# Will this change to a Trainium2 kernel pass its check?

The kernel runs 3 model parts in a row (w2v, aftf, olmo1) on the 8 cores of one Trainium2 chip. It is written with Tile and Bass and kept as a source tree under src/, which a build step joins into one file. The check builds it, runs it in the instruction-level simulator with the race detector on, and compares the outputs with a reference. The source before the change passes.

## The change

~~~diff
--- a/src/aftf/groups.py
+++ b/src/aftf/groups.py
@@ -1,8 +1,11 @@
 from types import SimpleNamespace
 from src.aftf.config import BA, BM, BUP, EPS, GA, GM, MINE
-ENTER = SimpleNamespace(T=MINE, z="zg2", h="x1_s", vec="vec2", gain=GA, bias=BA, bank=0)
-GROUP = SimpleNamespace(
-    T=MINE, mix="mix2_d", w="wo2", x="xC", z="zg2", h="h2_s", scratch="stg2", row=1, vec="vec2", gain=GM, bias=BM, eps=EPS, after="bd2", bank=0,
-    hd="h2_d", wup="wup2", hid="hid2", bup=BUP, wdn="wdn2", ps="p2_s", pd="p2_d", y="y2", all="y2_all",
-)
+ENTER = SimpleNamespace(T=MINE, at=0, z="zg2", h="x1_s", vec="vec2", gain=GA, bias=BA, bank=0)
+PROJECT = SimpleNamespace(T=MINE, mix="mix2_d", w="wo2", x="xC", z="zg2", scratch="stg2", row=1, eps=EPS, after="bd2", bank=0)
+def stripe(h):
+    return SimpleNamespace(
+        T=32, at=32 * h, z="zg2", h=f"h2_s{h}", vec="vec2", gain=GM, bias=BM, bank=2 * h, hd=f"h2_d{h}", wup="wup2", hid=f"hid2_{h}", bup=BUP,
+        wdn="wdn2", ps=f"p2_{h}_s", pd=f"p2_{h}_d", x="xC", y="y2",
+    )
+STRIPES = (stripe(0), stripe(1))
 
--- a/src/aftf/plan.py
+++ b/src/aftf/plan.py
@@ -20,12 +20,12 @@
     "mix2_s": (119 * KB, (128, 8, 64), BF16, 10, 12),
     "mix2_d": (120 * KB, (128, 8, 64), BF16, 10, 12),
     "xC": (110 * KB, (64, 1024), F32, 8, 15),
-    "zg2": (116 * KB, (64, 1024), BF16, 8, 15),
-    "h2_s": (124 * KB + 512, (128, 8, 64), BF16, 12, 14),
-    "h2_d": (127 * KB, (128, 8, 512), BF16, 12, 14),
-    "hid2": (155 * KB, (128, 4, 512), BF16, 14, 14),
-    "p2_s": (165 * KB, (128, 8, 512), BF16, 14, 15),
-    "p2_d": (173 * KB, (128, 8, 512), BF16, 14, 15),
+    "zg2": (205 * KB, (64, 1024), BF16, 8, 15),
+    **{f"h2_s{h}": (124 * KB + 512 + 512 * h, (128, 8, 32), BF16, 12, 14) for h in range(2)},
+    **{f"h2_d{h}": ((127 + 4 * h) * KB, (128, 8, 256), BF16, 10, 14) for h in range(2)},
+    **{f"hid2_{h}": ((155 + 2 * h) * KB, (128, 4, 256), BF16, 14, 14) for h in range(2)},
+    **{f"p2_{h}_s{j}": ((165 + 4 * h + 2 * j) * KB, (128, 8, 128), BF16, 14, 15) for h in range(2) for j in range(2)},
+    **{f"p2_{h}_d{j}": ((173 + 4 * h + 2 * j) * KB, (128, 8, 128), BF16, 10, 15) for h in range(2) for j in range(2)},
     "y2": (193 * KB, (64, 1024), BF16, 15, 17),
     "bo2": (199 * KB, (64, 1024), BF16, 5, 8),
     "bd2": (201 * KB, (64, 1024), BF16, 5, 15),
--- a/src/common/arena.py
+++ b/src/common/arena.py
@@ -1,5 +1,5 @@
 from src.common.types import BF16, F32
-SIZE = 205 * 1024
+SIZE = 207 * 1024
 PAIRS = 4
 def width(shape, dtype):
     n = 4 if dtype == F32 else 2
--- a/src/common/finish.py
+++ b/src/common/finish.py
@@ -2,16 +2,16 @@
 from src.common.types import ALU
 def run(K, p):
     nc, a, T = K.nc, K.A, p.T
-    pd, x, y = a[p.pd], a[p.x], a[p.y]
+    x, y, rows = a[p.x], a[p.y], slice(p.at, p.at + T)
     with section(K, "finish_" + p.y) as s:
         for half in range(2):
             ps, cols = a.bank(p.bank + half), slice(512 * half, 512 * half + 512)
+            pd = a[f"{p.pd}{half}"]
             for j in range(4):
                 for r in range(8):
-                    c = T * (4 * half + j)
-                    mm = nc.tensor.matmul(ps[0:T, 128 * j : 128 * j + 128], lhsT=pd[:, r, c : c + T], rhs=a["ident"][:, :], start=r == 0, stop=r == 7)
+                    mm = nc.tensor.matmul(ps[rows, 128 * j : 128 * j + 128], lhsT=pd[:, r, T * j : T * j + T], rhs=a["ident"][:, :], start=r == 0, stop=r == 7)
             s.dve.wait(s.pe.tick(mm))
-            s.dve.tick(nc.vector.tensor_tensor(out=y[:, cols], in0=x[:, cols], in1=ps[0:T, :], op=ALU.add))
-        s.last(s.pe, pd, a["ident"])
+            s.dve.tick(nc.vector.tensor_tensor(out=y[rows, cols], in0=x[rows, cols], in1=ps[rows, :], op=ALU.add))
+            s.last(s.pe, pd, a["ident"])
         s.last(s.dve, x, y, a.pair[p.bank // 2])
 
--- a/src/common/mlp.py
+++ b/src/common/mlp.py
@@ -24,11 +24,13 @@
                 mm = nc.tensor.matmul(ps, lhsT=w[:, k, 128 * j : 128 * j + 128], rhs=cols, start=k == 0, stop=k == 7)
             s.act.wait(s.pe.tick(mm))
             b, out = a[p.vec][:, p.bup + j : p.bup + j + 1], hid[:, j, r0 * T : r0 * T + nr * T]
+            s.last(s.pe, h, w)
+            s.last(s.act, hid, a[p.vec], a.pair[3])
             banks.give(s.act.tick(nc.scalar.activation(out=out, in_=ps, func=ACTF.Gelu_apprx_tanh, bias=b)))
             yield
 def down(K, s, p, banks, tiles):
     nc, a, T = K.nc, K.A, p.T
-    w, hid, out = a[p.wdn], a[p.hid], a[p.ps]
+    w, hid = a[p.wdn], a[p.hid]
     s.pe.wait(*banks.emptied[-1:])
     for j in tiles:
         for r0, nr in chunks(T):
@@ -37,22 +39,21 @@
                 mm = nc.tensor.matmul(ps, lhsT=w[:, k, 128 * j : 128 * j + 128], rhs=hid[:, k, r0 * T : r0 * T + nr * T], start=k == 0, stop=k == 3)
             e, copy = ((s.dve, nc.vector.tensor_copy), (s.act, nc.scalar.copy))[banks.i % 2]
             e.wait(s.pe.tick(mm))
-            banks.give(e.tick(copy(out[:, r0 : r0 + nr, T * j : T * j + T], ps.rearrange("p (s t) -> p s t", t=T))))
+            out = a[f"{p.ps}{j // 4}"]
+            s.last(s.pe, w, hid)
+            s.last(e, out, a.pair[3])
+            banks.give(e.tick(copy(out[:, r0 : r0 + nr, T * (j % 4) : T * (j % 4) + T], ps.rearrange("p (s t) -> p s t", t=T))))
             yield
 def run(K, p, ups=(), downs=(), beside=None, loads=()):
     a = K.A
     with section(K, f"mlp_{p.hid}_{len(ups)}{len(downs)}") as s:
-        banks, other = Banks(K, s), beside and beside(K, s)
-        for n, steps in ((2, up(K, s, p, banks, ups)), (1, down(K, s, p, banks, downs))):
-            for i, _ in enumerate(steps):
+        banks = Banks(K, s)
+        if beside:
+            beside.into(s)
+        for other, steps in ((None, up(K, s, p, banks, ups)), (beside, down(K, s, p, banks, downs))):
+            for _ in steps:
                 if banks.i == 1:
                     K.stream.put(K, s, loads, (s.pe, 1))
-                for _ in range(n if other else 0):
+                if other:
                     other.step()
-        if other:
-            other.close()
-        s.last(s.pe, *([a[p.hd], a[p.wup]] if ups else []), *([a[p.wdn]] if downs else []), a[p.hid])
-        s.last(s.act, a[p.hid], *([a[p.vec]] if ups else []), a.pair[3], *([a[p.ps]] if downs else []))
-        if downs:
-            s.last(s.dve, a[p.ps], a.pair[3])
 
--- a/src/common/project.py
+++ b/src/common/project.py
@@ -26,8 +26,8 @@
     z, h, vec, ps = a[p.z], a[p.h], a[p.vec], a.half(p.bank + 2)
     with section(K, "columns_" + p.h) as s:
         for k in range(8):
-            x = z[0:T, :].rearrange("p (f k) -> p f k", k=8)[:, :, k]
-            step = nc.tensor.transpose(ps[:, T * k : T * k + T], x, a["ident"][0:T, 0:T])
+            x = z[p.at : p.at + T, :].rearrange("p (f k) -> p f k", k=8)[:, :, k]
+            step = nc.tensor.transpose(ps[:, T * k : T * k + T], x, a["ident"][p.at : p.at + T, p.at : p.at + T])
         s.dve.wait(s.pe.tick(step))
         for k in range(8):
             s1, s2 = vec[:, p.gain + k : p.gain + k + 1], vec[:, p.bias + k : p.bias + k + 1]
--- a/src/common/section.py
+++ b/src/common/section.py
@@ -3,30 +3,31 @@
 def whole(t):
     return t[tuple(slice(None) for _ in t.shape)]
 class Clock:
-    def __init__(self, engine, sem):
-        self.engine, self.sem, self.n, self.seen = engine, sem, 0, {}
+    def __init__(self, section, engine, sem):
+        self.section, self.engine, self.sem, self.n, self.seen = section, engine, sem, 0, {}
     def tick(self, step):
         step.then_inc(self.sem, 1)
         self.n += 1
         return self, self.n
     def wait(self, *marks):
         for clock, n in marks:
-            if self.seen.get(clock, 0) < n:
+            if clock.section is self.section and self.seen.get(clock, 0) < n:
                 self.seen[clock] = n
                 self.engine.wait_ge(clock.sem, n)
 class Section:
     def __init__(self, nc, sems, done):
-        self.done, self.at_end, self.loads = done, [], {}
-        self.sp = Clock(nc.sync, None)
-        self.clocks = [Clock(getattr(nc, e), s) for e, s in zip(ENGINES, sems)]
+        self.done, self.at_end, self.loads = done, {}, {}
+        self.sp = Clock(self, nc.sync, None)
+        self.clocks = [Clock(self, getattr(nc, e), sem) for e, sem in zip(ENGINES, sems)]
         self.pe, self.act, self.dve, self.pool = self.clocks
     def free(self, mark, *tensors):
         self.done.setdefault((mark[0].sem, mark[1]), []).extend(map(whole, tensors))
     def last(self, clock, *tensors):
-        self.at_end.append((clock, tensors))
+        for t in tensors:
+            self.at_end[clock, t.name] = t
     def close(self):
-        for clock, tensors in self.at_end:
-            self.free((clock, clock.n), *tensors)
+        for (clock, _), t in self.at_end.items():
+            self.free((clock, clock.n), t)
         for c in self.clocks:
             if c.n:
                 self.done.setdefault((c.sem, c.n), [])
--- a/src/olmo1/plan.py
+++ b/src/olmo1/plan.py
@@ -7,7 +7,7 @@
     **{f"upw{i}": (GATE_AT[i] * KB + 8 * KB, (128, 2, 8, 256), BF16, (8, 9, 12, 13)[i], 16) for i in range(4)},
     **{f"dn{i}": (DOWN_AT[i] * KB, (128, 8, 2, 256), BF16, (15, 15, 14, 14)[i], 17) for i in range(4)},
     "z3_s": (67 * KB, (128, 16, 32), BF16, 15, 16),
-    "z3_d": (135 * KB, (128, 8, 512), BF16, 15, 16),
+    "z3_d": (135 * KB, (128, 8, 512), BF16, 11, 16),
     "sel": (42 * KB, (32, 224), BF16, 14, 17),
     "sel_f": (43 * KB, (32, 224), F32, 14, 14),
     "res3": (20 * KB, (32, 8, 256), BF16, 16, 17),
@@ -16,7 +16,7 @@
     "sg0": (178 * KB, (128, 256), F32, 16, 16),
     "sg1": (179 * KB, (128, 256), F32, 16, 16),
     "y3": (177 * KB, (128, 2, 256), BF16, 17, 17),
-    "y2c": (151 * KB, (32, 8, 256), BF16, 15, 17),
+    "y2c": (16 * KB, (32, 8, 256), BF16, 15, 17),
     "vec3": (197 * KB + 320, (128, 16), F32, 0, 15),
     "vec3_b": (197 * KB + 384, (128, 16), BF16, 0, 5),
 }
--- a/src/schedule.py
+++ b/src/schedule.py
@@ -22,11 +22,12 @@
             stages(K)
 def stages(K):
     a, load_ = K.A, K.stream.issue
-    A, B, C = GROUP["A"], GROUP["B"], aftf_groups.GROUP
+    A, B, (C, D) = GROUP["A"], GROUP["B"], aftf_groups.STRIPES
     load_(K, "first", load.first(K))
     load.vectors(K)
+    load.biases(K)
     consts.make(K)
-    with exchange.round_of(K, 8, "h0_d0", "h0_d1", "mixA_d", "mixB_d", "hA_d", "hB_d", "pA_d", "x1_d"):
+    with exchange.round_of(K, 9, "h0_d0", "h0_d1", "mixA_d", "mixB_d", "hA_d", "hB_d", "pA_d0", "pA_d1", "x1_d"):
         w2v_enter.run(K, 0)
         load.cast(K)
         for b in range(2):
@@ -34,59 +35,76 @@
             gather_rows(K, f"h0_d{b}", f"h0_s{b}")
             if b == 0:
                 w2v_enter.run(K, 1)
+        load.residual(K)
         qkv.run(K, 0)
         qkv.run(K, 1, load.second(K) + aftf_load.early(K))
-        load.biases(K)
-        load.residual(K)
-        attend.run(K, w2v.A, (0, 1))
+        both = attend.Attend(K, (w2v.A, w2v.B))
+        attend.steps(K, both, 12)
         scatter(K, "mixA_d", "mixA_s")
         aftf_load.vectors(K)
         olmo1_load.vectors(K)
         aftf_load.biases(K)
+        attend.steps(K, both, 3)
         project.run(K, A)
+        attend.steps(K, both, 2)
         project.columns(K, A)
         gather_rows(K, "hA_d", "hA_s")
-        mlp.run(K, A, range(4), range(8), beside=lambda K, s: attend.Attend(K, s, w2v.B, (0, 1)))
-        scatter(K, "pA_d", "pA_s")
+        attend.steps(K, both, 4)
+        mlp.run(K, A, range(4))
+        mlp.run(K, A, downs=range(4), beside=both)
+        scatter(K, "pA_d0", "pA_s0")
+        mlp.run(K, A, downs=range(4, 8))
+        scatter(K, "pA_d1", "pA_s1")
         scatter(K, "mixB_d", "mixB_s")
         near.run(K)
+        finish.run(K, A)
+        enter.run(K, a["yA"])
+        load_(K, "olmo1_0", olmo1_load.gate_up(K, 0))
         project.run(K, B)
-        finish.run(K, A)
-        load_(K, "aftf_late", aftf_load.late(K) + olmo1_load.gate_up(K, 0))
-        enter.run(K, a["yA"])
+        project.columns(K, aftf_groups.ENTER)
+        gather_rows(K, "x1_d", "x1_s")
         project.columns(K, B)
         gather_rows(K, "hB_d", "hB_s")
-        project.columns(K, aftf_groups.ENTER)
-        gather_rows(K, "x1_d", "x1_s")
+        load_(K, "aftf_late", aftf_load.late(K))
+    mix.run(K)
     mlp.run(K, B, range(4), loads=olmo1_load.gate_up(K, 1))
-    with exchange.round_of(K, 5, "y0_root", "mix2_d", "h2_d", "p2_d", "pB_d"):
-        mix.run(K)
+    with exchange.round_of(K, 11, "y0_root", "mix2_d", "h2_d0", "h2_d1", "p2_0_d0", "p2_0_d1", "p2_1_d0", "p2_1_d1", "pB_d0", "pB_d1", "z3_d"):
         scatter(K, "mix2_d", "mix2_s")
-        stores.send_stripes(K, a["y0_root"], w2v.A.stripes, a["yA"])
-        mlp.run(K, B, downs=(0, 1, 2, 3, 4))
-        project.run(K, C)
-        mlp.run(K, B, downs=(5, 6))
-        project.columns(K, C)
-        gather_rows(K, "h2_d", "h2_s")
-        mlp.run(K, B, downs=(7,))
-        scatter(K, "pB_d", "pB_s")
-        mlp.run(K, C, range(4), range(8), loads=olmo1_load.gate_up(K, 2) + olmo1_load.gate_up(K, 3))
-        scatter(K, "p2_d", "p2_s")
-    with exchange.round_of(K, 3, "y0_root", "y1_root", "z3_d"):
-        finish.run(K, B)
-        load_(K, "olmo1_4", olmo1_load.down(K, 0) + olmo1_load.down(K, 1) + olmo1_load.down(K, 2) + olmo1_load.down(K, 3))
+        mlp.run(K, B, downs=(0, 1, 2, 3))
+        project.run(K, aftf_groups.PROJECT)
+        mlp.run(K, B, downs=(4, 5))
+        for p in (C, D):
+            project.columns(K, p)
+            gather_rows(K, p.hd, p.h)
+        mlp.run(K, B, downs=(6, 7))
+        mlp.run(K, C, range(4), range(4), loads=olmo1_load.gate_up(K, 2) + olmo1_load.gate_up(K, 3))
+        scatter(K, "p2_0_d0", "p2_0_s0")
+        mlp.run(K, C, downs=range(4, 8))
+        scatter(K, "p2_0_d1", "p2_0_s1")
+        mlp.run(K, D, range(4))
         finish.run(K, C)
         olmo1_enter.run(K, a["y2"])
+        mlp.run(K, D, downs=range(2))
         olmo1_enter.columns(K)
         exchange.gather(K, a["z3_d"][:, :, :], a["z3_s"][:, :, :].rearrange("p c t -> p (c t)"))
-        stores.send_stripes(K, a["y0_root"], w2v.B.stripes, a["yB"])
-        stores.send_stripes(K, a["y1_root"], ((0, 1), (256, 1)), a["y2"])
-    down.selector(K)
-    with exchange.round_of(K, 6, "res3", "hid3_d0", "hid3_d1", "hid3_d2", "hid3_d3", "y2_root"):
+        scatter(K, "pB_d0", "pB_s0")
+        scatter(K, "pB_d1", "pB_s1")
+        mlp.run(K, D, downs=range(2, 8))
+        scatter(K, "p2_1_d0", "p2_1_s0")
+        scatter(K, "p2_1_d1", "p2_1_s1")
+        stores.send_stripes(K, a["y0_root"], w2v.A.stripes, a["yA"])
+    with exchange.round_of(K, 8, "y0_root", "y1_root", "res3", "hid3_d0", "hid3_d1", "hid3_d2", "hid3_d3", "y2_root"):
+        finish.run(K, B)
+        finish.run(K, D)
         scatter(K, "res3", "y2c")
+        down.selector(K)
+        load_(K, "olmo1_4", olmo1_load.down(K, 0) + olmo1_load.down(K, 1) + olmo1_load.down(K, 2) + olmo1_load.down(K, 3))
         for q in range(4):
             gateup.quarter(K, q)
             exchange.gather(K, a[f"hid3_d{q}"][:, :, :], a[f"hid3_s{q}"][:, :, :].rearrange("p j t -> p (j t)"))
+            if q == 0:
+                stores.send_stripes(K, a["y0_root"], w2v.B.stripes, a["yB"])
+                stores.send_stripes(K, a["y1_root"], ((0, 1), (256, 1)), a["y2"])
         stores.store(K, 0, a["y0_root"])
         stores.store(K, 1, a["y1_root"])
         down.run(K)
--- a/src/w2v/attend.py
+++ b/src/w2v/attend.py
@@ -3,7 +3,7 @@
 from src.w2v.config import BLOCK
 def units(g, b):
     q0, n = g.spans[b]
-    return [(b, e, q0 + 128 * i, 128 * i) for i in range(n // 128) for e in range(2)] + [(b, None, q0 + n - 64, n - 64)]
+    return [(g, b, e, q0 + 128 * i, 128 * i) for i in range(n // 128) for e in range(2)] + [(g, b, None, q0 + n - 64, n - 64)]
 def pieces(g, b):
     q, end = g.spans[b][0], sum(g.spans[b])
     while q < end:
@@ -11,84 +11,89 @@
         yield q - g.spans[b][0], q // 256, q % 256 // 32, (stop - q) // 32
         q = stop
 class Attend:
-    def __init__(self, K, s, g, blocks):
-        self.K, self.s, self.g, self.blocks, self.i = K, s, g, blocks, 0
-        self.todo = [u for b in blocks for u in units(g, b)]
-        self.ends = {sum(u[0] <= b for u in self.todo): b for b in blocks}
+    def __init__(self, K, groups):
+        self.K, self.s, self.i = K, None, 0
+        self.todo = [u for g in groups for b in range(2) for u in units(g, b)]
         self.exps, self.scaled, self.flipped, self.copied, self.mixed = [], [], [], [], []
+    def into(self, s):
+        self.s = s
+        return self
+    def ends(self, i):
+        return 0 <= i < len(self.todo) and (i + 1 == len(self.todo) or self.todo[i + 1][:2] != self.todo[i][:2])
     def step(self):
-        K, s, g, i, n, copied = self.K, self.s, self.g, self.i, len(self.todo), self.copied
+        K, s, i, n = self.K, self.s, self.i, len(self.todo)
         if i < n:
-            self.exps.append(weigh(K, s, g, self.todo[i], i, self.exps[i - 2 : i - 1], self.flipped[i - 4 : i - 3]))
+            self.exps.append(weigh(K, s, self.todo[i], i, self.exps[-2:-1], self.flipped[i - 4 : i - 3]))
         if 0 <= i - 1 < n:
             self.scaled.append(scale(K, s, i - 1, self.exps[i - 1]))
         if 0 <= i - 4 < n:
-            copied.append(copy(K, s, self.todo[i - 4], i - 4, self.flipped[i - 4]))
+            self.copied.append(copy(K, s, self.todo[i - 4], i - 4, self.flipped[i - 4]))
         if 0 <= i - 3 < n:
-            self.flipped.append(flip(K, s, i - 3, self.scaled[i - 3], copied[-1:]))
-        if i - 4 in self.ends:
-            self.mixed.append(mix(K, s, g, self.ends[i - 4], copied[i - 6 : i - 4], self.mixed[-1:]))
+            self.flipped.append(flip(K, s, i - 3, self.scaled[i - 3], self.copied[-1:]))
+        if self.ends(i - 4):
+            self.mixed.append(mix(K, s, *self.todo[i - 4][:2], self.copied[-2:], self.mixed[-1:]))
         self.i += 1
-        return self.i < n + 5
-    def close(self):
-        while self.step():
-            pass
-        s, g, a, blocks = self.s, self.g, self.K.A, self.blocks
-        s.last(s.pe, a["q" + g.name], a["kT"], a["v"], a["ident"], *(a[f"p{i}"] for i in range(4)), *(a[f"pT{2 * b + e}"] for b in blocks for e in range(2)))
-        s.last(s.dve, a[f"mix{g.name}_s"], a["att1"], a.pair[2])
-        s.last(s.act, a.pair[0], a.pair[1], a.pair[2])
-def weigh(K, s, g, unit, i, pair_free, p_free):
+def weigh(K, s, unit, i, pair_free, p_free):
     nc, a = K.nc, K.A
-    b, e, q0, _ = unit
-    q, kT, ps, p, st = a["q" + g.name], a["kT"], a.pair[i % 2], a[f"p{i % 4}"], a["att1"][:, i, :]
+    g, b, e, q0, _ = unit
+    q, kT, pair, p, att = a["q" + g.name], a["kT"], a.pair[i % 2], a[f"p{i % 4}"], a["att1"]
+    st = att[:, i, :]
     s.pe.wait(*pair_free)
     for half in range(2):
         c = BLOCK * b + 320 * half
         for e1 in (0, 1) if e is None else (e,):
             rows = slice(64 * e1, 64 * e1 + 64)
-            out, cols = (ps[rows, half, 0:320], slice(q0, q0 + 64)) if e is None else (ps[:, half, 0:320], slice(q0, q0 + 128))
+            out, cols = (pair[rows, half, 0:320], slice(q0, q0 + 64)) if e is None else (pair[:, half, 0:320], slice(q0, q0 + 128))
             step = nc.tensor.matmul(out, lhsT=q[rows, cols], rhs=kT[rows, c : c + 320], start=True, stop=True)
     s.dve.wait(s.pe.tick(step))
-    top = s.dve.tick(nc.vector.tensor_reduce(out=st[:, 0:1], in_=ps[:, :, 0:320], axis=AX.XY, op=ALU.max, negate=True))
+    top = s.dve.tick(nc.vector.tensor_reduce(out=st[:, 0:1], in_=pair[:, :, 0:320], axis=AX.XY, op=ALU.max, negate=True))
     s.act.wait(top, *p_free)
     out = p[:, :].rearrange("p (h c) -> p h c", h=2)
-    return s.act.tick(nc.scalar.activation(out=out, in_=ps[:, :, 0:320], func=ACTF.Exp, bias=st[:, 0:1], scale=1.0, accum_out=st[:, 1:2]))
+    s.last(s.pe, q, kT)
+    s.last(s.act, pair, att, p)
+    return s.act.tick(nc.scalar.activation(out=out, in_=pair[:, :, 0:320], func=ACTF.Exp, bias=st[:, 0:1], scale=1.0, accum_out=st[:, 1:2]))
 def scale(K, s, i, ready):
-    nc, p, st = K.nc, K.A[f"p{i % 4}"], K.A["att1"][:, i, :]
+    nc, p, att = K.nc, K.A[f"p{i % 4}"], K.A["att1"]
+    st = att[:, i, :]
     s.dve.wait(ready)
     s.dve.wait(s.dve.tick(nc.vector.reciprocal(st[:, 2:3], st[:, 1:2])))
+    s.last(s.dve, p, att)
     return s.dve.tick(nc.vector.tensor_scalar(out=p[:, :], in0=p[:, :], scalar1=st[:, 2:3], scalar2=None, op0=ALU.mult))
 def flip(K, s, i, ready, bank_free):
     nc, p, ps = K.nc, K.A[f"p{i % 4}"], K.A.half(4)
     s.pe.wait(ready, *bank_free)
     for r in range(5):
         step = nc.tensor.transpose(ps[:, 128 * r : 128 * r + 128], p[:, 128 * r : 128 * r + 128], K.A["ident"][:, :])
+    s.last(s.pe, p, K.A["ident"], K.A.pair[2])
     return s.pe.tick(step)
 def copy(K, s, unit, i, ready):
     nc, a = K.nc, K.A
-    b, e, _, c = unit
+    _, b, e, _, c = unit
     cols = a.half(4)[:, 0:640].rearrange("p (r t) -> p r t", r=5)
     clock, put = (s.dve, nc.vector.tensor_copy) if i % 4 == 3 else (s.act, nc.scalar.copy)
     clock.wait(ready)
-    if e is None:
-        put(a[f"pT{2 * b}"][:, :, c : c + 64], cols[:, :, 0:64])
-        return clock.tick(put(a[f"pT{2 * b + 1}"][:, :, c : c + 64], cols[:, :, 64:128]))
-    return clock.tick(put(a[f"pT{2 * b + e}"][:, :, c : c + 128], cols))
+    for e1 in (0, 1) if e is None else (e,):
+        pT, n = a[f"pT{2 * b + e1}"], 64 if e is None else 128
+        step = put(pT[:, :, c : c + n], cols[:, :, 64 * e1 : 64 * e1 + 64] if e is None else cols)
+        s.last(clock, pT, a.pair[2])
+    return clock.tick(step)
 def mix(K, s, g, b, ready, bank_free):
     nc, a, n = K.nc, K.A, g.spans[b][1]
-    out = a.bank(5)[:, 0:n]
+    out, mixed = a.bank(5)[:, 0:n], a[f"mix{g.name}_s"]
     s.pe.wait(*ready, *bank_free)
     for r in range(5):
         for e in range(2):
-            rows = slice(64 * e, 64 * e + 64)
-            step = nc.tensor.matmul(out[rows, :], lhsT=a["v"][:, 5 * b + r, rows], rhs=a[f"pT{2 * b + e}"][:, r, 0:n], start=r == 0, stop=r == 4)
+            rows, pT = slice(64 * e, 64 * e + 64), a[f"pT{2 * b + e}"]
+            step = nc.tensor.matmul(out[rows, :], lhsT=a["v"][:, 5 * b + r, rows], rhs=pT[:, r, 0:n], start=r == 0, stop=r == 4)
+            s.last(s.pe, pT, a["v"])
     s.dve.wait(s.pe.tick(step))
     for c, h, s0, ns in pieces(g, b):
-        dst = a[f"mix{g.name}_s"][:, s0 : s0 + ns, 32 * h : 32 * h + 32]
-        src = out[:, c : c + 32 * ns].rearrange("p (s i) -> p s i", i=32)
-        step = nc.vector.tensor_copy(dst, src)
+        step = nc.vector.tensor_copy(mixed[:, s0 : s0 + ns, 32 * h : 32 * h + 32], out[:, c : c + 32 * ns].rearrange("p (s i) -> p s i", i=32))
+    s.last(s.dve, mixed, a.pair[2])
     return s.dve.tick(step)
-def run(K, g, blocks):
-    with section(K, f"attend{g.name}{blocks[0]}") as s:
-        Attend(K, s, g, blocks).close()
+def steps(K, attend, n):
+    with section(K, f"attend{attend.i}") as s:
+        attend.into(s)
+        for _ in range(n):
+            attend.step()
 
--- a/src/w2v/enter.py
+++ b/src/w2v/enter.py
@@ -3,7 +3,7 @@
 from src.common.section import section
 from src.w2v.config import EPS
 from src.w2v.load import BA, GA
-COLUMNS = [SimpleNamespace(T=80, z=f"xe{b}", h=f"h0_s{b}", vec="vec1", gain=GA, bias=BA, bank=2 * b) for b in range(2)]
+COLUMNS = [SimpleNamespace(T=80, at=0, z=f"xe{b}", h=f"h0_s{b}", vec="vec1", gain=GA, bias=BA, bank=2 * b) for b in range(2)]
 def run(K, b):
     nc, a = K.nc, K.A
     x, sc = a[f"xe{b}"], a["st1"][0:80, b, :]
--- a/src/w2v/groups.py
+++ b/src/w2v/groups.py
@@ -5,7 +5,7 @@
     n = g.name
     return SimpleNamespace(
         T=g.mine, mix=f"mix{n}_d", w="wo1", x="x" + n, z="zg", h=f"h{n}_s", scratch="stg1", row="AB".index(n), vec="vec1", gain=GM, bias=BM, eps=EPS,
-        after="bd1", bank=bank, hd=f"h{n}_d", wup="wup1", hid="hid" + n, bup=BUP, wdn="wdn1", ps=f"p{n}_s", pd=f"p{n}_d", y="y" + n, all=f"y{n}_all",
+        after="bd1", bank=bank, hd=f"h{n}_d", wup="wup1", hid="hid" + n, bup=BUP, wdn="wdn1", ps=f"p{n}_s", pd=f"p{n}_d", y="y" + n, at=0,
     )
 GROUP = {"A": names(A, 0), "B": names(B, 0)}
 
--- a/src/w2v/load.py
+++ b/src/w2v/load.py
@@ -9,14 +9,13 @@
         t = K.A[f"xe{b}"]
         out.append((t, t[0:64, :], x[bass.ds(K.rank * 64 + 640 * b, 64), :]))
         out.append((t, t[64:80, :], x[bass.ds(K.rank * 16 + 640 * b + 512, 16), :]))
-    return out + [folded(K, f"w{n}1", "w2v_w_" + n) for n in "kqv"]
-def second(K):
-    rest = []
     for g in (A, B):
         t = K.A[f"x{g.name}b"]
         for h, (start, step) in enumerate(g.stripes):
-            rest.append((t, t[32 * h : 32 * h + 32, :], rows(K.ins["w2v_x"], start, step, K.rank * 32, 32)))
-    return rest + [blocked(K, "wo1", "w2v_w_o"), folded(K, "wup1", "w2v_w_up"), blocked(K, "wdn1", "w2v_w_down")]
+            out.append((t, t[32 * h : 32 * h + 32, :], rows(x, start, step, K.rank * 32, 32)))
+    return out + [folded(K, f"w{n}1", "w2v_w_" + n) for n in "vkq"]
+def second(K):
+    return [blocked(K, "wo1", "w2v_w_o"), folded(K, "wup1", "w2v_w_up"), blocked(K, "wdn1", "w2v_w_down")]
 def vectors(K):
     nc, i, s = K.nc, K.ins, K.A["vec1_b"]
     for name, c, n in (("g_a", GA, 8), ("b_a", BA, 8), ("b_q", BQ, 1), ("b_k", BK, 1), ("b_v", BV, 1), ("g_m", GM, 8), ("b_m", BM, 8)):
@@ -31,5 +30,5 @@
 def residual(K):
     for g in (A, B):
         x = K.A["x" + g.name]
-        K.nc.gpsimd.tensor_tensor(out=x[:, :], in0=K.A[f"x{g.name}b"][:, :], in1=K.A["bo1"][0 : g.mine, :], op=ALU.add)
+        K.nc.vector.tensor_tensor(out=x[:, :], in0=K.A[f"x{g.name}b"][:, :], in1=K.A["bo1"][0 : g.mine, :], op=ALU.add)
 
--- a/src/w2v/plan.py
+++ b/src/w2v/plan.py
@@ -34,10 +34,10 @@
     "hB_d": (143 * KB, (128, 8, 768), BF16, 0, 9),
     "hidA": (155 * KB, (128, 4, 512), BF16, 6, 6),
     "hidB": (159 * KB, (128, 4, 768), BF16, 9, 11),
-    "pA_s": (165 * KB, (128, 8, 512), BF16, 6, 8),
-    "pA_d": (173 * KB, (128, 8, 512), BF16, 0, 8),
-    "pB_s": (181 * KB, (128, 8, 768), BF16, 11, 13),
-    "pB_d": (143 * KB, (128, 8, 768), BF16, 11, 13),
+    **{f"pA_s{h}": (165 * KB + 4096 * h, (128, 8, 256), BF16, 6, 8) for h in range(2)},
+    **{f"pA_d{h}": (173 * KB + 4096 * h, (128, 8, 256), BF16, 0, 8) for h in range(2)},
+    **{f"pB_s{h}": (181 * KB + 6144 * h, (128, 8, 384), BF16, 11, 13) for h in range(2)},
+    **{f"pB_d{h}": (143 * KB + 6144 * h, (128, 8, 384), BF16, 11, 13) for h in range(2)},
     "yA": (193 * KB, (64, 1024), BF16, 8, 10),
     "yB": (195 * KB, (96, 1024), BF16, 13, 14),
     "vec1_b": (199 * KB, (128, 40), BF16, 0, 0),
~~~

## Review

Nothing has been printed yet beyond the change itself, which re-cuts the second MLP into two stripes, re-orders the schedule and moves several tiles. What order of stages, section brackets and rounds does src/schedule.py set before the change?

~~~text
$ cat -n src/schedule.py | sed -n '1,80p'
1	from src.aftf import enter, mix, near
2	from src.aftf import groups as aftf_groups
3	from src.aftf import load as aftf_load
4	from src.aftf import plan as aftf_plan
5	from src.common import arena, consts, exchange, finish, mlp, project, stores
6	from src.common.context import Kernel
7	from src.olmo1 import down, gateup
8	from src.olmo1 import enter as olmo1_enter
9	from src.olmo1 import load as olmo1_load
10	from src.olmo1 import plan as olmo1_plan
11	from src.w2v import attend, load, qkv
12	from src.w2v import enter as w2v_enter
13	from src.w2v import config as w2v
14	from src.w2v import plan as w2v_plan
15	from src.w2v.groups import GROUP
16	PLAN = {**consts.PLAN, **w2v_plan.PLAN, **aftf_plan.PLAN, **olmo1_plan.PLAN}
17	def run(tc, ins, outs):
18	    nc = tc.nc
19	    with nc.sbuf_tensor("arena", [128, arena.SIZE // 4], arena.F32) as slab:
20	        K = Kernel(tc, ins, outs, arena.Arena(nc, slab, PLAN))
21	        with tc.manual_schedule():
22	            stages(K)
23	def stages(K):
24	    a, load_ = K.A, K.stream.issue
25	    A, B, C = GROUP["A"], GROUP["B"], aftf_groups.GROUP
26	    load_(K, "first", load.first(K))
27	    load.vectors(K)
28	    consts.make(K)
29	    with exchange.round_of(K, 8, "h0_d0", "h0_d1", "mixA_d", "mixB_d", "hA_d", "hB_d", "pA_d", "x1_d"):
30	        w2v_enter.run(K, 0)
31	        load.cast(K)
32	        for b in range(2):
33	            project.columns(K, w2v_enter.COLUMNS[b])
34	            gather_rows(K, f"h0_d{b}", f"h0_s{b}")
35	            if b == 0:
36	                w2v_enter.run(K, 1)
37	        qkv.run(K, 0)
38	        qkv.run(K, 1, load.second(K) + aftf_load.early(K))
39	        load.biases(K)
40	        load.residual(K)
41	        attend.run(K, w2v.A, (0, 1))
42	        scatter(K, "mixA_d", "mixA_s")
43	        aftf_load.vectors(K)
44	        olmo1_load.vectors(K)
45	        aftf_load.biases(K)
46	        project.run(K, A)
47	        project.columns(K, A)
48	        gather_rows(K, "hA_d", "hA_s")
49	        mlp.run(K, A, range(4), range(8), beside=lambda K, s: attend.Attend(K, s, w2v.B, (0, 1)))
50	        scatter(K, "pA_d", "pA_s")
51	        scatter(K, "mixB_d", "mixB_s")
52	        near.run(K)
53	        project.run(K, B)
54	        finish.run(K, A)
55	        load_(K, "aftf_late", aftf_load.late(K) + olmo1_load.gate_up(K, 0))
56	        enter.run(K, a["yA"])
57	        project.columns(K, B)
58	        gather_rows(K, "hB_d", "hB_s")
59	        project.columns(K, aftf_groups.ENTER)
60	        gather_rows(K, "x1_d", "x1_s")
61	    mlp.run(K, B, range(4), loads=olmo1_load.gate_up(K, 1))
62	    with exchange.round_of(K, 5, "y0_root", "mix2_d", "h2_d", "p2_d", "pB_d"):
63	        mix.run(K)
64	        scatter(K, "mix2_d", "mix2_s")
65	        stores.send_stripes(K, a["y0_root"], w2v.A.stripes, a["yA"])
66	        mlp.run(K, B, downs=(0, 1, 2, 3, 4))
67	        project.run(K, C)
68	        mlp.run(K, B, downs=(5, 6))
69	        project.columns(K, C)
70	        gather_rows(K, "h2_d", "h2_s")
71	        mlp.run(K, B, downs=(7,))
72	        scatter(K, "pB_d", "pB_s")
73	        mlp.run(K, C, range(4), range(8), loads=olmo1_load.gate_up(K, 2) + olmo1_load.gate_up(K, 3))
74	        scatter(K, "p2_d", "p2_s")
75	    with exchange.round_of(K, 3, "y0_root", "y1_root", "z3_d"):
76	        finish.run(K, B)
77	        load_(K, "olmo1_4", olmo1_load.down(K, 0) + olmo1_load.down(K, 1) + olmo1_load.down(K, 2) + olmo1_load.down(K, 3))
78	        finish.run(K, C)
79	        olmo1_enter.run(K, a["y2"])
80	        olmo1_enter.columns(K)
~~~

The schedule lines import exchange from src.common and open each round with exchange.round_of. How do the rounds, receive buffers and semaphores of src/common/exchange.py work, and what do the count arguments of round_of mean?

~~~text
$ cat -n src/common/exchange.py | sed -n '1,37p'
1	from contextlib import contextmanager
2	from concourse import mybir
3	from concourse.replica_groups import get_cc_xor_peer_info
4	from src.common.section import whole
5	from src.common.types import CORES, GROUPS
6	@contextmanager
7	def round_of(K, transfers, *filled):
8	    outs = [whole(K.A[n]) for n in filled]
9	    with K.tc.collective(replica_groups=GROUPS, shared_outs=outs, sems=transfers) as cc:
10	        K.round = (cc, iter(cc.sems))
11	        yield
12	        assert next(K.round[1], None) is None, "the round has transfers left"
13	def send(K, dst, src, **how):
14	    cc, sems = K.round
15	    arrived = next(sems)
16	    with K.nc.named_scope("send_" + src.tensor.name):
17	        inc = cc.remote_dma_broadcast_einops(dst, src, remote_sem=arrived, **how)
18	        cc.wait_inc(arrived, inc, acquire=[dst])
19	def gather(K, dst, src):
20	    send(K, dst, src, repeat="R p c -> S p R c")
21	def scatter(K, dst, src):
22	    send(K, dst, src, rearrange="R p S c -> S p R c")
23	def to_root(K, dst, parts):
24	    cc, sems = K.round
25	    arrived = next(sems)
26	    for place, src in parts(0):
27	        K.nc.gpsimd.dma_start(out=place, in_=src)
28	    for arm in K.tc.SwitchCoreId([mybir.EngineType.Pool], n=128):
29	        rank = arm.logical % CORES
30	        if rank:
31	            peer = get_cc_xor_peer_info(arm.logical, rank)
32	            for place, src in parts(rank):
33	                cc.remote_dma(place, src, remote_sem=arrived, pid=peer.peer_pid, routing_id=peer.peer_routing_id, dma_engine_mask=peer.peer_dma_mask)
34	        else:
35	            masks = [get_cc_xor_peer_info(arm.logical + r, r).peer_dma_mask for r in range(1, CORES)]
36	            cc.wait_entry_barrier(synchronizes=[whole(dst)])
37	            cc.wait_inc(arrived, len(parts(0)) * sum(m.bit_count() for m in masks), acquire=[whole(dst)])
~~~

The change edits src/common/section.py, which was not printed whole. How does src/common/section.py hand out semaphores, waits and the marks that free a tensor?

~~~text
$ cat -n src/common/section.py | sed -n '1,39p'
1	from contextlib import contextmanager
2	ENGINES = ("tensor", "scalar", "vector", "gpsimd")
3	def whole(t):
4	    return t[tuple(slice(None) for _ in t.shape)]
5	class Clock:
6	    def __init__(self, engine, sem):
7	        self.engine, self.sem, self.n, self.seen = engine, sem, 0, {}
8	    def tick(self, step):
9	        step.then_inc(self.sem, 1)
10	        self.n += 1
11	        return self, self.n
12	    def wait(self, *marks):
13	        for clock, n in marks:
14	            if self.seen.get(clock, 0) < n:
15	                self.seen[clock] = n
16	                self.engine.wait_ge(clock.sem, n)
17	class Section:
18	    def __init__(self, nc, sems, done):
19	        self.done, self.at_end, self.loads = done, [], {}
20	        self.sp = Clock(nc.sync, None)
21	        self.clocks = [Clock(getattr(nc, e), s) for e, s in zip(ENGINES, sems)]
22	        self.pe, self.act, self.dve, self.pool = self.clocks
23	    def free(self, mark, *tensors):
24	        self.done.setdefault((mark[0].sem, mark[1]), []).extend(map(whole, tensors))
25	    def last(self, clock, *tensors):
26	        self.at_end.append((clock, tensors))
27	    def close(self):
28	        for clock, tensors in self.at_end:
29	            self.free((clock, clock.n), *tensors)
30	        for c in self.clocks:
31	            if c.n:
32	                self.done.setdefault((c.sem, c.n), [])
33	@contextmanager
34	def section(K, name):
35	    done = {}
36	    with K.nc.named_scope(name), K.tc.tile_critical(name=name, done=done):
37	        s = Section(K.nc, K.sems, done)
38	        yield s
39	        s.close()
~~~

The section lines showed one set K.sems shared by all sections, counts that start at 0 in each Section and marks taken at close from clock.n. How does src/common/arena.py place tiles, banks and lifetimes, and which overlap checks does it make?

~~~text
$ cat -n src/common/arena.py | sed -n '1,28p'
1	from src.common.types import BF16, F32
2	SIZE = 205 * 1024
3	PAIRS = 4
4	def width(shape, dtype):
5	    n = 4 if dtype == F32 else 2
6	    for d in shape[1:]:
7	        n *= d
8	    return n
9	def check(plan):
10	    rows = [(o, o + width(s, t), a, b, n) for n, (o, s, t, a, b) in plan.items()]
11	    for i, (lo, hi, a, b, n) in enumerate(rows):
12	        assert hi <= SIZE and lo % 32 == 0, f"{n} ends at {hi}"
13	        for lo2, hi2, a2, b2, n2 in rows[:i]:
14	            assert hi <= lo2 or hi2 <= lo or b < a2 or b2 < a, f"{n} and {n2} share bytes in stages {max(a, a2)}..{min(b, b2)}"
15	class Arena:
16	    def __init__(self, nc, slab, plan):
17	        check(plan)
18	        base = nc.lookup_mloc(slab).addr
19	        self.t = {n: nc.alloc_sbuf_tensor_at(n, list(s), t, offset=base + o) for n, (o, s, t, _, _) in plan.items()}
20	        for name, shape in (("y0_root", [1280, 1024]), ("y1_root", [512, 1024]), ("y2_root", [256, 2048])):
21	            self.t[name] = nc.dram_tensor(name, shape, BF16)
22	        self.pair = [nc.alloc_psum_tensor(f"pair{i}", [128, 2, 512], F32) for i in range(PAIRS)]
23	    def __getitem__(self, name):
24	        return self.t[name]
25	    def bank(self, i):
26	        return self.pair[i // 2][:, i % 2, :]
27	    def half(self, i):
28	        return self.pair[i // 2][:, i % 2, :].bitcast(BF16)
~~~

The earlier results showed the section clock and the round mechanics, while the diff showed only part of the w2v tile offsets. Which offset, shape and lifetime does each w2v tile have in src/w2v/plan.py?

~~~text
$ cat -n src/w2v/plan.py | sed -n '1,51p'
1	from src.common.types import BF16, F32
2	KB = 1024
3	PLAN = {
4	    **{f"xe{b}": ((155 + 2 * b) * KB, (80, 1024), BF16, 0, 0) for b in range(2)},
5	    **{f"h0_s{b}": (159 * KB + 1280 * b, (128, 8, 80), BF16, 0, 1) for b in range(2)},
6	    **{f"h0_d{b}": (10 * KB * b, (128, 8, 640), BF16, 0, 1) for b in range(2)},
7	    "wq1": (121 * KB, (128, 8, 128), BF16, 0, 1),
8	    "wk1": (123 * KB, (128, 8, 128), BF16, 0, 1),
9	    "wv1": (125 * KB, (128, 8, 128), BF16, 0, 1),
10	    "vT": (190 * KB, (128, 640), BF16, 1, 1),
11	    "qA": (46 * KB, (128, 512), BF16, 1, 6),
12	    "qB": (47 * KB, (128, 768), BF16, 1, 6),
13	    "kT": (48 * KB + 512, (128, 1280), BF16, 1, 6),
14	    "v": (51 * KB, (128, 10, 128), BF16, 1, 6),
15	    "p0": (54 * KB, (128, 640), BF16, 2, 6),
16	    "p1": (54 * KB + 1280, (128, 640), BF16, 2, 6),
17	    "p2": (54 * KB + 2560, (128, 640), BF16, 2, 6),
18	    "p3": (54 * KB + 3840, (128, 640), BF16, 2, 6),
19	    **{f"pT{i}": ((0, 181)[i // 2] * KB + 4480 * (i % 2), (128, 5, 448), BF16, 2, 6) for i in range(4)},
20	    "wo1": (70 * KB, (128, 8, 1024), BF16, 0, 7),
21	    "wup1": (86 * KB, (128, 8, 512), BF16, 0, 9),
22	    "wdn1": (94 * KB, (128, 4, 1024), BF16, 0, 11),
23	    "xA": (102 * KB, (64, 1024), F32, 0, 8),
24	    "xB": (106 * KB, (96, 1024), F32, 0, 13),
25	    "xAb": (110 * KB, (64, 1024), BF16, 0, 1),
26	    "xBb": (112 * KB, (96, 1024), BF16, 0, 1),
27	    "mixA_s": (114 * KB, (128, 8, 64), BF16, 2, 4),
28	    "mixA_d": (115 * KB, (128, 8, 64), BF16, 0, 4),
29	    "mixB_s": (116 * KB, (128, 8, 96), BF16, 3, 7),
30	    "mixB_d": (117 * KB + 512, (128, 8, 96), BF16, 0, 7),
31	    "hA_s": (121 * KB, (128, 8, 64), BF16, 4, 6),
32	    "hB_s": (122 * KB, (128, 8, 96), BF16, 7, 9),
33	    "hA_d": (127 * KB, (128, 8, 512), BF16, 0, 6),
34	    "hB_d": (143 * KB, (128, 8, 768), BF16, 0, 9),
35	    "hidA": (155 * KB, (128, 4, 512), BF16, 6, 6),
36	    "hidB": (159 * KB, (128, 4, 768), BF16, 9, 11),
37	    "pA_s": (165 * KB, (128, 8, 512), BF16, 6, 8),
38	    "pA_d": (173 * KB, (128, 8, 512), BF16, 0, 8),
39	    "pB_s": (181 * KB, (128, 8, 768), BF16, 11, 13),
40	    "pB_d": (143 * KB, (128, 8, 768), BF16, 11, 13),
41	    "yA": (193 * KB, (64, 1024), BF16, 8, 10),
42	    "yB": (195 * KB, (96, 1024), BF16, 13, 14),
43	    "vec1_b": (199 * KB, (128, 40), BF16, 0, 0),
44	    "vec1": (197 * KB, (128, 40), F32, 0, 13),
45	    "bo1": (66 * KB, (96, 1024), BF16, 0, 1),
46	    "bd1": (68 * KB, (96, 1024), BF16, 0, 13),
47	    "st1": (62 * KB + 512, (128, 2, 16), F32, 0, 1),
48	    "stg1": (197 * KB + 768, (128, 2, 16), F32, 4, 13),
49	    "att1": (63 * KB, (128, 20, 4), F32, 2, 6),
50	    "zg": (64 * KB, (96, 1024), BF16, 4, 7),
51	}
~~~

The earlier results showed the section clock and the round mechanics, while the diff showed only part of the aftf tile offsets. Which offset, shape and lifetime does each aftf tile have in src/aftf/plan.py?

~~~text
$ cat -n src/aftf/plan.py | sed -n '1,37p'
1	from src.common.types import BF16, F32
2	KB = 1024
3	PLAN = {
4	    "pos": (42 * KB, (128, 4, 512), BF16, 0, 9),
5	    "nearT": (16 * KB, (128, 4, 512), BF16, 6, 10),
6	    "wq2": (22 * KB, (128, 8, 128), BF16, 0, 10),
7	    "wk2": (24 * KB, (128, 8, 128), BF16, 0, 10),
8	    "wv2": (20 * KB, (128, 8, 128), BF16, 0, 10),
9	    "wup2": (26 * KB, (128, 8, 512), BF16, 0, 14),
10	    "wdn2": (34 * KB, (128, 4, 1024), BF16, 0, 14),
11	    "wo2": (70 * KB, (128, 8, 1024), BF16, 8, 12),
12	    "x1_s": (123 * KB + 512, (128, 8, 64), BF16, 8, 10),
13	    "x1_d": (135 * KB, (128, 8, 512), BF16, 0, 10),
14	    "heT": (62 * KB, (128, 512), BF16, 10, 10),
15	    "hvT": (63 * KB, (128, 512), BF16, 10, 10),
16	    "sig": (64 * KB, (128, 512), BF16, 10, 10),
17	    "heN": (65 * KB, (128, 4, 128), BF16, 10, 10),
18	    "hvN": (66 * KB, (128, 4, 128), BF16, 10, 10),
19	    "rden": (114 * KB, (128, 512), F32, 10, 10),
20	    "mix2_s": (119 * KB, (128, 8, 64), BF16, 10, 12),
21	    "mix2_d": (120 * KB, (128, 8, 64), BF16, 10, 12),
22	    "xC": (110 * KB, (64, 1024), F32, 8, 15),
23	    "zg2": (116 * KB, (64, 1024), BF16, 8, 15),
24	    "h2_s": (124 * KB + 512, (128, 8, 64), BF16, 12, 14),
25	    "h2_d": (127 * KB, (128, 8, 512), BF16, 12, 14),
26	    "hid2": (155 * KB, (128, 4, 512), BF16, 14, 14),
27	    "p2_s": (165 * KB, (128, 8, 512), BF16, 14, 15),
28	    "p2_d": (173 * KB, (128, 8, 512), BF16, 14, 15),
29	    "y2": (193 * KB, (64, 1024), BF16, 15, 17),
30	    "bo2": (199 * KB, (64, 1024), BF16, 5, 8),
31	    "bd2": (201 * KB, (64, 1024), BF16, 5, 15),
32	    "vec2": (197 * KB + 160, (128, 40), F32, 0, 15),
33	    "vec2_b": (198 * KB, (128, 40), BF16, 0, 5),
34	    "stg2": (197 * KB + 512, (128, 3, 16), F32, 4, 15),
35	    "negmax": (198 * KB + 512, (128, 8), F32, 5, 10),
36	    "bkrow": (198 * KB + 128, (1, 128), BF16, 0, 10),
37	}
~~~

The exchange lines pass shared_outs and acquire and call wait_entry_barrier, and the section lines open tile_critical with a done dict. What do the docs say about shared outputs, entry barriers and critical sections?

~~~text
$ grep -rnE 'shared_outs|entry.barrier|tile_critical|acquire=' docs
(library or docs, not printed)
~~~

The docs grep pointed to 02-tile.md lines 86 to 89 and 118 to 140 for users outside Tile's view and for critical sections. Which waits does Tile add around such a section with a done dict?

~~~text
$ cat -n docs/trainium-docs/programming-models/02-tile.md | sed -n '76,155p'
(library or docs, not printed)
~~~

The plan files showed yA and y2 at one offset, and whether the library tracks raw addresses or tensor names was not shown. Where does the library check a read of memory that another tensor has since overwritten or that is unwritten?

~~~text
$ grep -rnE 'def alloc_sbuf_tensor_at|another tensor|stale read|uninitiali[sz]ed read|unwritten|overlapping (tensor|alloc)|SBUF_(SIZE|BYTES)|sbuf_size|usable_sbuf' lib/concourse
(library or docs, not printed)
~~~

The grep pointed to bass_interp_rust.pyi line 462 for reads of another tensor's bytes. When exactly does the simulator raise such a read, by tensor name or by byte value?

~~~text
$ cat -n lib/concourse/bass_interp_rust.pyi | sed -n '440,500p'
(library or docs, not printed)
~~~

The schedule lines showed yA sent by stores.send_stripes at line 65 in the old order, while the rows read from the source were not shown. Which rows of the source tile does send_stripes read for each stripe?

~~~text
$ cat -n src/common/stores.py | sed -n '1,11p'
1	from src.common import exchange
2	from src.w2v.config import rows
3	def send_stripes(K, dst, stripes, src):
4	    def parts(rank):
5	        return [(rows(dst, first, step, 32 * rank, 32), src[32 * h : 32 * h + 32, :]) for h, (first, step) in enumerate(stripes)]
6	    exchange.to_root(K, dst, parts)
7	def send_columns(K, dst, src):
8	    exchange.to_root(K, dst, lambda rank: [(dst[:, 256 * rank : 256 * rank + 256].rearrange("(i p) n -> p i n", i=2), src[:, :, :])])
9	def store(K, out, src):
10	    with K.tc.If(K.rank == 0):
11	        K.nc.sync.dma_start(out=K.outs[out][:, :], in_=src[:, :])
~~~

The attend change indexes att1 (20 slots) by one counter across both groups, and the units per group were not shown. Which spans, stripes and block sizes does src/w2v/config.py give to groups A and B?

~~~text
$ cat -n src/w2v/config.py | sed -n '1,22p'
1	from dataclasses import dataclass
2	from concourse import bass
3	D, HEADS, HD, HID = 1024, 16, 64, 4096
4	BLOCK, BLOCKS, TOKENS = 640, 2, 1280
5	EPS = 1e-5
6	@dataclass(frozen=True)
7	class Group:
8	    name: str
9	    stripes: tuple
10	    spans: tuple
11	    @property
12	    def tokens(self):
13	        return 256 * len(self.stripes)
14	    @property
15	    def mine(self):
16	        return 32 * len(self.stripes)
17	A = Group("A", ((1, 2), (513, 2)), ((0, 320), (320, 192)))
18	B = Group("B", ((0, 2), (512, 2), (1024, 1)), ((0, 320), (320, 448)))
19	def rows(ap, first, step, start, n):
20	    if step == 1:
21	        return ap[bass.ds(start + first, n), :]
22	    return ap.rearrange("(n two) d -> n two d", two=2)[bass.ds(start + first // 2, n), first % 2, :]
~~~

The decisive pair is yA and y2, both at 193 KB. Does the late read of yA stop the run?

## Verdict

1. The change moves the send of yA from the start of round 2 to its end, after finish of stripe 0, and leaves both plan lines alone: yA (src/w2v/plan.py line 41) and y2 (src/aftf/plan.py line 29) are (64, 1024) BF16 at 193 KB.
2. Before, schedule line 65 sent yA ahead of line 78, which writes y2. arena.check compares the hand-written stages (8 to 10, 15 to 17), so it still accepts the overlap.
3. Now finish writes y2 rows 0 to 31 first. send_stripes then reads yA rows 0 to 31 (stores.py line 5; exchange.py lines 27 and 33). Those rows then hold bytes of y2. By bass_interp_rust.pyi lines 461 to 463, a read of unwritten bytes or of bytes that another tensor wrote last raises, unless check_uninitialized_reads is off (it is on by default). This fires as a bad read.
4. Attention fits: 8 + 12 units fill the 20 slots of att1.
5. Transfers match: 9, 11 and 8 sends.

Forecast: bad read.

## The check

~~~text
tile_stack_w2v_aftf_olmo1.py: 35 modules, 1036 lines
E   concourse.bass_interp.WorkerFailure: Worker process crashed during simulation: 1 (exit code 1), 2 (exit code 1), 3 (exit code 1), 4 (exit code 1), 5 (exit code 1), 6 (exit code 1), 7 (exit code 1), 8 (exit code 1)
E   Worker 1 raised RuntimeError: Attempt to read data for sbuf tensor timed_kernel/yA_145 (id: 58) accessed memory that's potentially conflicting with
E     - timed_kernel/y2_189 (debug: Some(OpDebugInfo(OpDebugInfoData { op_name: None, tensorizer_id: None, filename: Some("tile_stack_w2v_aftf_olmo1.py"), lineno: Some(377), bass_funcname: Some("common_arena__Arena.__init__"), kernel_name: Some("test_tile_stack_w2v_aftf_olmo1:timed_kernel"), 
E    [len(self.mem_ids) = 140]
E   caused by RuntimeError: in instruction I-2242: OpDebugInfo(OpDebugInfoData { op_name: None, tensorizer_id: None, filename: Some("tile_stack_w2v_aftf_olmo1.py"), lineno: Some(430), bass_funcname: Some("common_exchange__to_root"), kernel_name: Some("test_tile_stack_w2v_aftf_olmo1:timed_kernel"), 
E   (The other workers' errors are in this exception's `raised`, and on stderr.)
1 failed
~~~

## Finding the cause

The run answered yes: worker 1 stopped on a read of yA that conflicts with y2, in to_root. y2 needs 2 KB that nothing uses in stages 15 to 17. In the changed source, which plan lines place tiles between 190 and 207 KB?

~~~text
$ grep -rnE '\((19[0-9]|20[0-9]) \* KB|y2"|bo2"' src
src/olmo1/plan.py:20:    "vec3": (197 * KB + 320, (128, 16), F32, 0, 15),
src/olmo1/plan.py:21:    "vec3_b": (197 * KB + 384, (128, 16), BF16, 0, 5),
src/olmo1/enter.py:27:            step = nc.vector.tensor_copy(a["y2c"][:, 4 * h : 4 * h + 4, :].rearrange("p s n -> p (s n)"), a["y2"][0:32, :])
src/olmo1/enter.py:30:        s.last(s.dve, vec, a["y2"], a["y2c"])
src/schedule.py:86:        olmo1_enter.run(K, a["y2"])
src/schedule.py:107:                stores.send_stripes(K, a["y1_root"], ((0, 1), (256, 1)), a["y2"])
src/common/consts.py:4:    "ident": (203 * KB, (128, 128), BF16, 0, 17),
src/common/consts.py:5:    "power": (203 * KB + 256, (128, 8), F32, 0, 17),
src/common/consts.py:6:    "ones": (204 * KB, (1, 512), BF16, 0, 17),
src/aftf/groups.py:8:        wdn="wdn2", ps=f"p2_{h}_s", pd=f"p2_{h}_d", x="xC", y="y2",
src/aftf/plan.py:23:    "zg2": (205 * KB, (64, 1024), BF16, 8, 15),
src/aftf/plan.py:29:    "y2": (193 * KB, (64, 1024), BF16, 15, 17),
src/aftf/plan.py:30:    "bo2": (199 * KB, (64, 1024), BF16, 5, 8),
src/aftf/plan.py:31:    "bd2": (201 * KB, (64, 1024), BF16, 5, 15),
src/aftf/plan.py:32:    "vec2": (197 * KB + 160, (128, 40), F32, 0, 15),
src/aftf/plan.py:33:    "vec2_b": (198 * KB, (128, 40), BF16, 0, 5),
src/aftf/plan.py:34:    "stg2": (197 * KB + 512, (128, 3, 16), F32, 4, 15),
src/aftf/plan.py:35:    "negmax": (198 * KB + 512, (128, 8), F32, 5, 10),
src/aftf/plan.py:36:    "bkrow": (198 * KB + 128, (1, 128), BF16, 0, 10),
src/aftf/enter.py:12:        s.pool.tick(nc.gpsimd.tensor_tensor(out=a["xC"][:, :], in0=x[:, :], in1=a["bo2"][:, :], op=ALU.add))
src/aftf/enter.py:14:        s.last(s.pool, x, a["xC"], a["bo2"], a["power"])
src/aftf/load.py:12:    nc.scalar.dma_start(out=K.A["bo2"][:, :], in_=i["aftf_b_o"][:].unsqueeze(0).broadcast_to([64, 1024]))
src/w2v/plan.py:10:    "vT": (190 * KB, (128, 640), BF16, 1, 1),
src/w2v/plan.py:41:    "yA": (193 * KB, (64, 1024), BF16, 8, 10),
src/w2v/plan.py:42:    "yB": (195 * KB, (96, 1024), BF16, 13, 14),
src/w2v/plan.py:43:    "vec1_b": (199 * KB, (128, 40), BF16, 0, 0),
src/w2v/plan.py:44:    "vec1": (197 * KB, (128, 40), F32, 0, 13),
src/w2v/plan.py:48:    "stg1": (197 * KB + 768, (128, 2, 16), F32, 4, 13),
~~~

The round 3 overlap of hid3_d0 with xB is open. The docstring at tile.py lines 605 to 622 describes the ready signal. When does that signal wait for this core's accesses of the shared outputs?

~~~text
$ cat -n lib/concourse/tile.py | sed -n '600,660p'
(library or docs, not printed)
~~~

tile.py builds the ready signal after line 2414. At what point of the round is it issued, and which buffers does it release?

~~~text
$ cat -n lib/concourse/tile.py | sed -n '2408,2487p'
(library or docs, not printed)
~~~

The schedule now differs from the printed one. What is the order of finish, sends, loads and rounds from stage mix.run to the end of the changed src/schedule.py?

~~~text
$ cat -n src/schedule.py | sed -n '68,118p'
68	        load_(K, "aftf_late", aftf_load.late(K))
69	    mix.run(K)
70	    mlp.run(K, B, range(4), loads=olmo1_load.gate_up(K, 1))
71	    with exchange.round_of(K, 11, "y0_root", "mix2_d", "h2_d0", "h2_d1", "p2_0_d0", "p2_0_d1", "p2_1_d0", "p2_1_d1", "pB_d0", "pB_d1", "z3_d"):
72	        scatter(K, "mix2_d", "mix2_s")
73	        mlp.run(K, B, downs=(0, 1, 2, 3))
74	        project.run(K, aftf_groups.PROJECT)
75	        mlp.run(K, B, downs=(4, 5))
76	        for p in (C, D):
77	            project.columns(K, p)
78	            gather_rows(K, p.hd, p.h)
79	        mlp.run(K, B, downs=(6, 7))
80	        mlp.run(K, C, range(4), range(4), loads=olmo1_load.gate_up(K, 2) + olmo1_load.gate_up(K, 3))
81	        scatter(K, "p2_0_d0", "p2_0_s0")
82	        mlp.run(K, C, downs=range(4, 8))
83	        scatter(K, "p2_0_d1", "p2_0_s1")
84	        mlp.run(K, D, range(4))
85	        finish.run(K, C)
86	        olmo1_enter.run(K, a["y2"])
87	        mlp.run(K, D, downs=range(2))
88	        olmo1_enter.columns(K)
89	        exchange.gather(K, a["z3_d"][:, :, :], a["z3_s"][:, :, :].rearrange("p c t -> p (c t)"))
90	        scatter(K, "pB_d0", "pB_s0")
91	        scatter(K, "pB_d1", "pB_s1")
92	        mlp.run(K, D, downs=range(2, 8))
93	        scatter(K, "p2_1_d0", "p2_1_s0")
94	        scatter(K, "p2_1_d1", "p2_1_s1")
95	        stores.send_stripes(K, a["y0_root"], w2v.A.stripes, a["yA"])
96	    with exchange.round_of(K, 8, "y0_root", "y1_root", "res3", "hid3_d0", "hid3_d1", "hid3_d2", "hid3_d3", "y2_root"):
97	        finish.run(K, B)
98	        finish.run(K, D)
99	        scatter(K, "res3", "y2c")
100	        down.selector(K)
101	        load_(K, "olmo1_4", olmo1_load.down(K, 0) + olmo1_load.down(K, 1) + olmo1_load.down(K, 2) + olmo1_load.down(K, 3))
102	        for q in range(4):
103	            gateup.quarter(K, q)
104	            exchange.gather(K, a[f"hid3_d{q}"][:, :, :], a[f"hid3_s{q}"][:, :, :].rearrange("p j t -> p (j t)"))
105	            if q == 0:
106	                stores.send_stripes(K, a["y0_root"], w2v.B.stripes, a["yB"])
107	                stores.send_stripes(K, a["y1_root"], ((0, 1), (256, 1)), a["y2"])
108	        stores.store(K, 0, a["y0_root"])
109	        stores.store(K, 1, a["y1_root"])
110	        down.run(K)
111	        stores.send_columns(K, a["y2_root"], a["y3"])
112	    stores.store(K, 2, a["y2_root"])
113	def gather_rows(K, dst, src):
114	    exchange.gather(K, K.A[dst][:, :, :], K.A[src][:, :, :].rearrange("p k t -> p (k t)"))
115	def scatter(K, dst, src):
116	    exchange.scatter(K, K.A[dst][:, :, :], K.A[src][:, :, :])
~~~

The plan lines show bo2 (stages 5 to 8) and vec1_b (stage 0) at 199 KB, so 199 to 201 KB is free later. Except on HBM pairs, tile.py hands the shared outputs as release= to the first signal at the round's opening. Does gateup.quarter wait for anything a peer sends after its finish?

~~~text
$ cat -n src/olmo1/gateup.py | sed -n '1,22p'
1	from src.common.section import section
2	from src.common.types import ACTF, ALU
3	def quarter(K, q):
4	    nc, a = K.nc, K.A
5	    z, hid = a["z3_d"], a[f"hid3_s{q}"]
6	    names = (f"gate{q}", f"upw{q}")
7	    with section(K, f"gateup{q}") as s:
8	        for j in range(2):
9	            ps, sg = a.pair[(2 * q + j) % 4], a[f"sg{j}"]
10	            for i, w in enumerate(names):
11	                for c in range(16):
12	                    lhsT = a[w][:, c // 8, c % 8, 128 * j : 128 * j + 128]
13	                    step = nc.tensor.matmul(ps[:, i, 0:256], lhsT=lhsT, rhs=z[:, :, 32 * c : 32 * c + 32], start=c == 0, stop=c == 15)
14	                full = s.pe.tick(step)
15	                if i == 0:
16	                    s.act.wait(full)
17	                    ready = s.act.tick(nc.scalar.activation(out=sg[:, :], in_=ps[:, 0, 0:256], func=ACTF.Silu))
18	            s.dve.wait(full, ready)
19	            done = s.dve.tick(nc.vector.tensor_tensor(out=hid[:, j, :], in0=sg[:, :], in1=ps[:, 1, 0:256], op=ALU.mult))
20	            s.free(done, a.pair[(2 * q + j) % 4], sg)
21	        s.last(s.pe, z, *(a[w] for w in names))
22	        s.last(s.dve, hid)
~~~

The schedule lines show finish of B and of stripe 1 inside round 3, behind its opening signal. Whether the race detector compares times or follows order edges for writes by peers was not shown. Which docs lines name the race detector?

~~~text
$ grep -rnE '[Rr]ace detector' docs
(library or docs, not printed)
~~~

The gateup lines show that quarter reads z3_d, which is gathered in round 2 ahead of both finishes of round 3, so the round 3 overlap stays open. This patch gives y2 its own bytes. Does the yA send now read the bytes of yA?

The message names a read of yA, in to_root, that meets bytes written through y2. Both tiles are (64, 1024) BF16 at 193 KB (src/w2v/plan.py line 41, src/aftf/plan.py line 29). The change moved the yA send to src/schedule.py line 95, behind finish of stripe 0 at line 85, which writes y2 rows 0 to 31 over yA. The plan still says that yA ends in stage 10, so arena.check let the overlap through. At 199 KB, 2 KB are free by then: bo2 ends in stage 8, as its reader aftf/enter.py line 12 does, and vec1_b ends in stage 0. y2 moves there, and the stages of yA now reach its late send.

~~~diff
--- a/src/aftf/plan.py
+++ b/src/aftf/plan.py
@@ -26,7 +26,7 @@
     **{f"hid2_{h}": ((155 + 2 * h) * KB, (128, 4, 256), BF16, 14, 14) for h in range(2)},
     **{f"p2_{h}_s{j}": ((165 + 4 * h + 2 * j) * KB, (128, 8, 128), BF16, 14, 15) for h in range(2) for j in range(2)},
     **{f"p2_{h}_d{j}": ((173 + 4 * h + 2 * j) * KB, (128, 8, 128), BF16, 10, 15) for h in range(2) for j in range(2)},
-    "y2": (193 * KB, (64, 1024), BF16, 15, 17),
+    "y2": (199 * KB, (64, 1024), BF16, 15, 17),
     "bo2": (199 * KB, (64, 1024), BF16, 5, 8),
     "bd2": (201 * KB, (64, 1024), BF16, 5, 15),
     "vec2": (197 * KB + 160, (128, 40), F32, 0, 15),
--- a/src/w2v/plan.py
+++ b/src/w2v/plan.py
@@ -38,7 +38,7 @@
     **{f"pA_d{h}": (173 * KB + 4096 * h, (128, 8, 256), BF16, 0, 8) for h in range(2)},
     **{f"pB_s{h}": (181 * KB + 6144 * h, (128, 8, 384), BF16, 11, 13) for h in range(2)},
     **{f"pB_d{h}": (143 * KB + 6144 * h, (128, 8, 384), BF16, 11, 13) for h in range(2)},
-    "yA": (193 * KB, (64, 1024), BF16, 8, 10),
+    "yA": (193 * KB, (64, 1024), BF16, 8, 15),
     "yB": (195 * KB, (96, 1024), BF16, 13, 14),
     "vec1_b": (199 * KB, (128, 40), BF16, 0, 0),
     "vec1": (197 * KB, (128, 40), F32, 0, 13),
~~~

The read of yA no longer meets bytes of y2, and the check likely passes. The remaining risk is a race of the peers' hid3_d0 and hid3_d1 sends with the reads of xB and xC by finish in round 3, which the race detector would likely name.

~~~text
tile_stack_w2v_aftf_olmo1.py: 35 modules, 1036 lines
E   concourse.bass_interp.WorkerRaceCondition: Worker process crashed during simulation: 1 (exit code 1), 2 (exit code 1), 3 (exit code 1), 4 (exit code 1), 5 (exit code 1), 6 (exit code 1), 7 (exit code 1), 8 (exit code 1)
E   Worker 1 raised bass_rust.RaceCondition: Multi-core race on timed_kernel/hid3_d0_218: prior op issued by core 0, current op issued by core 6 (detected on core 0)
E   WRITE(timed_kernel/hid3_d0_218) without proper synchronization with prior op READ(timed_kernel/xB_124) which is core 0 DVE instruction #234, but this WRITE is only synchronized with core 0 DVE instructions through #232.
E   Prior Instruction I-2573 : DVE TensorTensor wait:S[steps_tensor]>=143 out=[dt.bfloat16@timed_kernel/yB_146_set+512:[[1024, 96], [1, 512]]] in=[dt.float32@timed_kernel/xB_124_set+512:[[1024, 96], [1, 512]], dt.float32@pair0_set+512:[[1024, 96], [1, 512]]] op=AluOpType.add  update:S[steps_vector]++1 layer=timed_kernel/finish_yB
E   Current Instruction I-2766 :  PL RemoteDMABroadcastHostgenTriggerAnt wait:S[steps_tensor]>=132 out=[dt.bfloat16@timed_kernel/hid3_d0_218_set:[[4096, 128], [1, 4096]]] in=[dt.bfloat16@timed_kernel/hid3_s0_214_set:[[512, 128], [1, 512]]] contiguous_bytes=1024 remote_sem=110 remote_sem_name=collective_1_88 local_sem_update=SyncUpdate(sync_type='semaphore', id=130, ant_name='DMAHOSTGEN1_88', update_mode='sem-add-imm', update_value=16, update_reg=None) src_stride_d=0 src_stride_i=262144 src_stride_j=0 dst_stride_s=1024 dst_stride_i=262144 dst_stride_j=0 dim_i=128 dim_j=1 dst_shared=False cce=0 cce_dtype=0 replica_group_size=8 port_peer_only=False  layer=timed_kernel/send_timed_kernel/hid3_s0_214
E   Prior READ AP: PhysicalAccessPattern(ap=[[1024, 96], [1, 512]], offset=512, dtype=dt.float32, dynamic_ap_info=None, memref='timed_kernel/xB_124', memsetref='timed_kernel/xB_124_set', shape_register=None, bass_ap=None)
E   Current WRITE AP: PhysicalAccessPattern(ap=[[4096, 128], [1, 512]], offset=3072, dtype=dt.bfloat16, dynamic_ap_info=None, memref='timed_kernel/hid3_d0_218', memsetref='timed_kernel/hid3_d0_218_set', shape_register=None, bass_ap=None)
E   Shadow view of prior READ:844
E   Shadow view of current WRITE:1867
E   Prior Instruction Traceback:
E     File "test_sim_stack_w2v_aftf_olmo1.py", line 1161, in test_tile_stack_w2v_aftf_olmo1
E       _rtest()
E     File "test_sim_stack_w2v_aftf_olmo1.py", line 867, in test_tile_stack_w2v_aftf_olmo1
E       _ret = tile_stack_w2v_aftf_olmo1_kernel(tc, ins, outs)
E     File "src/main.py:6, in tile_stack_w2v_aftf_olmo1_kernel
E       schedule__run(tc, ins, outs)
E     File "src/schedule.py:22, in schedule__run
E       schedule__stages(K)
E     File "src/schedule.py:97, in schedule__stages
E       common_finish__run(K, B)
E     File "src/common/finish.py:14, in common_finish__run
E       s.dve.tick(nc.vector.tensor_tensor(out=y[rows, cols], in0=x[rows, cols], in1=ps[rows, :], op=common_types__ALU.add))
E   Current Instruction Traceback:
E     File "test_sim_stack_w2v_aftf_olmo1.py", line 1161, in test_tile_stack_w2v_aftf_olmo1
E       _rtest()
E     File "test_sim_stack_w2v_aftf_olmo1.py", line 867, in test_tile_stack_w2v_aftf_olmo1
E       _ret = tile_stack_w2v_aftf_olmo1_kernel(tc, ins, outs)
E     File "src/main.py:6, in tile_stack_w2v_aftf_olmo1_kernel
E       schedule__run(tc, ins, outs)
E     File "src/schedule.py:22, in schedule__run
E       schedule__stages(K)
E     File "src/schedule.py:104, in schedule__stages
E       common_exchange__gather(K, a[f"hid3_d{q}"][:, :, :], a[f"hid3_s{q}"][:, :, :].rearrange("p j t -> p (j t)"))
E     File "src/common/exchange.py:20, in common_exchange__gather
E       common_exchange__send(K, dst, src, repeat="R p c -> S p R c")
E     File "src/common/exchange.py:17, in common_exchange__send
E       inc = cc.remote_dma_broadcast_einops(dst, src, remote_sem=arrived, **how)
E     File "concourse/tile.py", line 989, in remote_dma_broadcast_einops
E     File "concourse/bass.py", line 830, in remote_dma_broadcast_einops
E   (The other workers' errors are in this exception's `raised`, and on stderr.)
1 failed
~~~

The read of yA no longer fails: the run went past it, and the detector names the round 3 overlap left open before, core 6 writing hid3_d0 over xB that finish of B reads. This patch puts both finishes ahead of the round's opening. Does the detector then accept the peers' writes?

The message names the DVE read of xB in finish of B (src/schedule.py line 97) and the broadcast by core 6 into hid3_d0 (line 104). hid3_d0 lies at 102 to 110 KB over xB at 106 KB; hid3_d1 lies at 110 to 118 KB over xC at 110 KB, which finish of stripe 1 reads at line 98. The ready signal is traced when the round opens at line 96, ahead of both finishes; the message has the write synchronized with DVE instructions through #232, while the read is #234. A peer's quarter 0 reads z3_d, which is gathered at line 89, ahead of both. The change moved finish of B, and put finish of stripe 1, into the round that fills the hid3 tiles, behind its opening. Both now stand ahead of it.

~~~diff
--- a/src/schedule.py
+++ b/src/schedule.py
@@ -93,9 +93,9 @@
         scatter(K, "p2_1_d0", "p2_1_s0")
         scatter(K, "p2_1_d1", "p2_1_s1")
         stores.send_stripes(K, a["y0_root"], w2v.A.stripes, a["yA"])
+    finish.run(K, B)
+    finish.run(K, D)
     with exchange.round_of(K, 8, "y0_root", "y1_root", "res3", "hid3_d0", "hid3_d1", "hid3_d2", "hid3_d3", "y2_root"):
-        finish.run(K, B)
-        finish.run(K, D)
         scatter(K, "res3", "y2c")
         down.selector(K)
         load_(K, "olmo1_4", olmo1_load.down(K, 0) + olmo1_load.down(K, 1) + olmo1_load.down(K, 2) + olmo1_load.down(K, 3))
~~~

The ready signal of the last round now waits for the reads of xB and xC by both finishes, so the peers' writes into hid3_d0 and hid3_d1 are ordered behind them. The check likely passes, with a slightly later opening of that round.

~~~text
tile_stack_w2v_aftf_olmo1.py: 35 modules, 1036 lines
Relative error of output 0 in the simulator: 3.563e-03
Relative error of output 1 in the simulator: 4.766e-03
Relative error of output 2 in the simulator: 5.774e-03
1 passed
~~~

The fix was run again with one part left out at a time (lines of the changed kernel):
- src/aftf/plan.py:29: needed; without it: E   AssertionError: y2 and yA share bytes in stages 15..15
- src/schedule.py:96: needed; without it: E   concourse.bass_interp.WorkerFailure: Worker process crashed during simulation: 3 (exit code 1), 5 (exit code 1), 8 (exit code 1)
- src/schedule.py:97: needed; without it: E   concourse.bass_interp.WorkerRaceCondition: Worker process crashed during simulation: 2 (exit code 1), 4 (exit code 1), 5 (exit code 1), 7 (exit code 1), 8 (exit code 1)
- src/w2v/plan.py:41: not needed, the check passes without it.

What is left of the fix, which passes:

~~~diff
--- a/src/aftf/plan.py
+++ b/src/aftf/plan.py
@@ -26,7 +26,7 @@
     **{f"hid2_{h}": ((155 + 2 * h) * KB, (128, 4, 256), BF16, 14, 14) for h in range(2)},
     **{f"p2_{h}_s{j}": ((165 + 4 * h + 2 * j) * KB, (128, 8, 128), BF16, 14, 15) for h in range(2) for j in range(2)},
     **{f"p2_{h}_d{j}": ((173 + 4 * h + 2 * j) * KB, (128, 8, 128), BF16, 10, 15) for h in range(2) for j in range(2)},
-    "y2": (193 * KB, (64, 1024), BF16, 15, 17),
+    "y2": (199 * KB, (64, 1024), BF16, 15, 17),
     "bo2": (199 * KB, (64, 1024), BF16, 5, 8),
     "bd2": (201 * KB, (64, 1024), BF16, 5, 15),
     "vec2": (197 * KB + 160, (128, 40), F32, 0, 15),
--- a/src/schedule.py
+++ b/src/schedule.py
@@ -93,9 +93,9 @@
         scatter(K, "p2_1_d0", "p2_1_s0")
         scatter(K, "p2_1_d1", "p2_1_s1")
         stores.send_stripes(K, a["y0_root"], w2v.A.stripes, a["yA"])
+    finish.run(K, B)
+    finish.run(K, D)
     with exchange.round_of(K, 8, "y0_root", "y1_root", "res3", "hid3_d0", "hid3_d1", "hid3_d2", "hid3_d3", "y2_root"):
-        finish.run(K, B)
-        finish.run(K, D)
         scatter(K, "res3", "y2c")
         down.selector(K)
         load_(K, "olmo1_4", olmo1_load.down(K, 0) + olmo1_load.down(K, 1) + olmo1_load.down(K, 2) + olmo1_load.down(K, 3))
~~~

## Why

The changed src/schedule.py sent yA after finish of stripe 0 had written y2 at the same 193 KB; the first run stopped in to_root on that read of yA. With y2 at 199 KB, the next run raised a RaceCondition: core 6's write of hid3_d0 was not ordered behind core 0's read of xB by finish of B, inside the last round. With both finishes ahead of that round, the check passed. Leaving out line 96 or 97 of the fix failed; no printed message isolates hid3_d1 over xC.

The first patch slipped by leaving both finishes inside that round; the race named as a risk was real.

In these runs, reading yA failed after y2 was written on its bytes and held before that write or with y2 elsewhere; reading xB failed inside the round filling hid3_d0 and held ahead of it.

Read before the verdict: src/schedule.py:1-80, src/common/exchange.py:1-37, src/common/section.py:1-39, src/common/arena.py:1-28, src/w2v/plan.py:1-51, src/aftf/plan.py:1-37, docs/trainium-docs/programming-models/02-tile.md:76-155, lib/concourse/bass_interp_rust.pyi:440-500, src/common/stores.py:1-11, src/w2v/config.py:1-22.
